# Will this change to a Trainium2 kernel pass its check?

The kernel runs 3 model parts in a row (f5, fnetb, gmlpl) on the 8 cores of one Trainium2 chip. It is written with Tile and Bass and kept as a source tree under src/, which a build step joins into one file. The check builds it, runs it in the instruction-level simulator with the race detector on, and compares the outputs with a reference. The source before the change passes.

## The change

~~~diff
--- a/src/f5/attend.py
+++ b/src/f5/attend.py
@@ -4,84 +4,111 @@
 from src.f5.proj import split
 from src.f5.qkv import values
 UNITS = [(h, th) for h in range(2) for th in range(2)]
-def maxima(k, unit, m, ring):
-    (h, th), nc = unit, k.nc
-    cut = slice(HALF * th + 128 * m, HALF * th + 128 * m + 128)
-    for j in range(2):
-        ps = ring.next()[:, 0, :HALF]
-        nc.tensor.matmul(ps, lhsT=k[f"f5.q{h}"][:, cut], rhs=k[f"f5.k{h}"][:, HALF * j : HALF * j + HALF], start=True, stop=True)
-        nc.vector.tensor_reduce(out=k["f5.max"][:, 2 * h + th, m, j : j + 1], in_=ps, axis=AX.X, op=ALU.max)
-def row(k, unit, ring):
-    (h, th), nc = unit, k.nc
-    at = 2 * h + th
-    nc.vector.tensor_reduce(out=k["f5.maxb"][:, at, :], in_=k["f5.max"][:, at, :, :], axis=AX.X, op=ALU.max)
-    ps = ring.next()
-    for m in range(3):
-        nc.tensor.matmul(
-            ps[64:65, 0, 128 * m : 128 * m + 128], lhsT=k["f5.maxb"][:, at, m : m + 1], rhs=k["c.idb"][:], start=True, stop=True
-        )
-    nc.scalar.copy(out=k[f"f5.q{h}"][64:65, HALF * th : HALF * th + HALF], in_=ps[64:65, 0, :HALF])
-def scores(k, unit, r, ring):
-    (h, th), nc = unit, k.nc
-    ps = ring.next()
-    for j in range(2):
-        keys = k[f"f5.k{h}"][:, 128 * (r + j) : 128 * (r + j) + 128]
-        nc.tensor.matmul(ps[:, j, :HALF], lhsT=keys, rhs=k[f"f5.q{h}"][:, HALF * th : HALF * th + HALF], start=True, stop=True)
-    k.tables.activate(k[f"f5.p{th}"][:, r : r + 2, :], ps[:, :, :HALF], ACT.Exp, scale=SCALE)
-def mix(k, unit, r, acc):
-    h, th = unit
-    for j in range(2):
-        k.nc.tensor.matmul(
-            acc, lhsT=k["f5.v"][:, r + j, h, :], rhs=k[f"f5.p{th}"][:, r + j, :], start=r + j == 0, stop=r + j == TILES - 1
-        )
-def halves(unit, acc):
-    return (acc[64 * x : 64 * x + 64, :] for x in ((0, 1) if unit[0] == 0 else (1, 0)))
-def place(unit):
-    h, th = unit
-    return slice(64 * h, 64 * h + 64), slice(HALF * th, HALF * th + HALF)
-def invert(k, unit, acc, step):
-    rec = k["f5.sum"][place(unit)]
-    if step == 0:
-        k.tables.activate(rec, [*halves(unit, acc)][1], ACT.Ln)
-    else:
-        k.tables.activate(rec, rec, ACT.Exp, scale=-1.0)
-def normalize(k, unit, acc):
-    at = place(unit)
-    k.nc.vector.tensor_tensor(out=k["f5.mix"][at], in0=[*halves(unit, acc)][0], in1=k["f5.sum"][at], op=ALU.mult)
+class Steps:
+    def __init__(self, k):
+        self.k, self.pipe = k, k.pipe
+        self.small = [k.arena.bank(b) for b in (0, 1)]
+        self.wide = [k.arena.bank(b, 2) for b in (4, 6)]
+        self.accs = [k.arena.bank(b) for b in (2, 3)]
+        self.free = {}
+        self.turns = [0, 0]
+        self.top, self.row_done, self.weighed, self.inverse = {}, {}, {}, {}
+    def tiles(self):
+        names = [f"f5.{n}{h}" for n in "qkp" for h in range(2)] + ["f5.v", "f5.max", "f5.maxb", "f5.sum", "f5.mix", "c.idb"]
+        return [*(self.k[n] for n in names), *self.small, *self.wide, *self.accs]
+    def bank(self, ring, which):
+        i = self.turns[which] % len(ring)
+        self.turns[which] += 1
+        self.pipe.wait("pe", self.free.get((which, i)))
+        return ring[i], (which, i)
+    def maxima(self, unit, m):
+        (h, th), k, pipe = unit, self.k, self.pipe
+        cut = slice(HALF * th + 128 * m, HALF * th + 128 * m + 128)
+        for j in range(2):
+            ps, key = self.bank(self.small, 0)
+            keys = k[f"f5.k{h}"][:, HALF * j : HALF * j + HALF]
+            pipe.wait("dve", pipe.mark("pe", k.nc.tensor.matmul(ps[:, 0, :HALF], lhsT=k[f"f5.q{h}"][:, cut], rhs=keys, start=True, stop=True)))
+            out = k["f5.max"][:, 2 * h + th, m, j : j + 1]
+            self.free[key] = self.top[unit] = pipe.mark("dve", k.nc.vector.tensor_reduce(out=out, in_=ps[:, 0, :HALF], axis=AX.X, op=ALU.max))
+    def row(self, unit):
+        (h, th), k, pipe = unit, self.k, self.pipe
+        at = 2 * h + th
+        pipe.wait("dve", self.top[unit])
+        small = k.nc.vector.tensor_reduce(out=k["f5.maxb"][:, at, :], in_=k["f5.max"][:, at, :, :], axis=AX.X, op=ALU.max)
+        ps, key = self.bank(self.small, 0)
+        pipe.wait("pe", pipe.mark("dve", small))
+        for m in range(3):
+            out = ps[64:65, 0, 128 * m : 128 * m + 128]
+            last = k.nc.tensor.matmul(out, lhsT=k["f5.maxb"][:, at, m : m + 1], rhs=k["c.idb"][:], start=True, stop=True)
+        pipe.wait("act", pipe.mark("pe", last))
+        copy = k.nc.scalar.copy(out=k[f"f5.q{h}"][64:65, HALF * th : HALF * th + HALF], in_=ps[64:65, 0, :HALF])
+        self.free[key] = self.row_done[unit] = pipe.mark("act", copy)
+    def scores(self, unit, r):
+        (h, th), k, pipe = unit, self.k, self.pipe
+        ps, key = self.bank(self.wide, 1)
+        pipe.wait("pe", self.row_done[unit])
+        for j in range(2):
+            keys = k[f"f5.k{h}"][:, 128 * (r + j) : 128 * (r + j) + 128]
+            last = k.nc.tensor.matmul(ps[:, j, :HALF], lhsT=keys, rhs=k[f"f5.q{h}"][:, HALF * th : HALF * th + HALF], start=True, stop=True)
+        pipe.wait("act", pipe.mark("pe", last), self.free.get(("p", th, r)))
+        exp = k.tables.activate(k[f"f5.p{th}"][:, r : r + 2, :], ps[:, :, :HALF], ACT.Exp, scale=SCALE)
+        self.free[key] = self.weighed[unit, r] = pipe.mark("act", exp)
+    def mix(self, unit, r):
+        (h, th), k, at = unit, self.k, 2 * unit[0] + unit[1]
+        self.pipe.wait("pe", self.weighed[unit, r], self.free.get(("acc", at % 2)) if r == 0 else None)
+        for j in range(2):
+            last = k.nc.tensor.matmul(
+                self.accs[at % 2][:, 0, :HALF], lhsT=k["f5.v"][:, r + j, h, :], rhs=k[f"f5.p{th}"][:, r + j, :],
+                start=r + j == 0, stop=r + j == TILES - 1,
+            )
+        self.free["p", th, r] = self.pipe.mark("pe", last)
+    def place(self, unit):
+        (h, th), acc = unit, self.accs[(2 * unit[0] + unit[1]) % 2][:, 0, :HALF]
+        at = slice(64 * h, 64 * h + 64), slice(HALF * th, HALF * th + HALF)
+        return at, acc[64 * h : 64 * h + 64, :], acc[64 - 64 * h : 128 - 64 * h, :]
+    def invert(self, unit, step):
+        k, pipe, (at, _, sums) = self.k, self.pipe, self.place(unit)
+        rec = k["f5.sum"][at]
+        pipe.wait("act", self.free["p", unit[1], 4] if step == 0 else self.inverse[unit])
+        inst = k.tables.activate(rec, sums, ACT.Ln) if step == 0 else k.tables.activate(rec, rec, ACT.Exp, scale=-1.0)
+        self.inverse[unit] = pipe.mark("act", inst)
+    def normalize(self, unit):
+        k, (at, values, _) = self.k, self.place(unit)
+        self.pipe.wait("dve", self.inverse[unit])
+        inst = k.nc.vector.tensor_tensor(out=k["f5.mix"][at], in0=values, in1=k["f5.sum"][at], op=ALU.mult)
+        self.free["acc", (2 * unit[0] + unit[1]) % 2] = self.pipe.mark("dve", inst)
+def prologue(k):
+    split(k)
+    ring = BankRing(k.arena, (2, 3, 6, 7))
+    for m in range(2, TILES):
+        values(k, m, ring)
 def run(k):
-    small, wide = BankRing(k.arena, (0, 1)), BankRing(k.arena, (4, 6), 2)
+    prologue(k)
+    steps = Steps(k)
     tiles = [(unit, m) for unit in UNITS for m in range(3)]
-    def ahead(i):
-        if i < len(tiles):
-            maxima(k, *tiles[i], small)
-    accs, steps, rest = {}, [(u, r) for u in range(4) for r in range(3)], BankRing(k.arena, (2, 3))
-    split(k)
-    for i in range(3):
-        ahead(i)
-        if i < 2:
-            values(k, 2 + i, rest)
-    row(k, UNITS[0], small)
-    values(k, 4, rest)
-    values(k, 5, rest)
-    ahead(3)
-    for i, (u, r) in enumerate(steps):
-        scores(k, UNITS[u], 2 * r, wide)
-        if r == 0:
-            accs[u] = k.arena.bank(2 + u % 2)[:, 0, :HALF]
-        ahead(4 + i)
-        if i:
-            v, s = steps[i - 1]
-            mix(k, UNITS[v], 2 * s, accs[v])
-        if r < 2 and u > 0:
-            invert(k, UNITS[u - 1], accs[u - 1], r)
-        if r == 1 and u < 3:
-            row(k, UNITS[u + 1], small)
-        if r == 2 and u > 0:
-            normalize(k, UNITS[u - 1], accs[u - 1])
-    mix(k, UNITS[3], 4, accs[3])
-    invert(k, UNITS[3], accs[3], 0)
-    invert(k, UNITS[3], accs[3], 1)
-    k.tables.swap(ACT.Sqrt)
-    normalize(k, UNITS[3], accs[3])
+    order = [(u, r) for u in range(4) for r in range(3)]
+    with k.pipe.section(steps.tiles()):
+        for tile in tiles[:3]:
+            steps.maxima(*tile)
+        steps.row(UNITS[0])
+        steps.maxima(*tiles[3])
+        for i, (u, r) in enumerate(order):
+            steps.scores(UNITS[u], 2 * r)
+            if 4 + i < len(tiles):
+                steps.maxima(*tiles[4 + i])
+            if i:
+                v, s = order[i - 1]
+                steps.mix(UNITS[v], 2 * s)
+            if u and r < 2:
+                steps.invert(UNITS[u - 1], r)
+            if r == 1 and u < 3:
+                steps.row(UNITS[u + 1])
+            if u and r == 2:
+                steps.normalize(UNITS[u - 1])
+        steps.mix(UNITS[3], 4)
+        steps.invert(UNITS[3], 0)
+        steps.invert(UNITS[3], 1)
+        k.tables.swap(ACT.Sqrt)
+        steps.normalize(UNITS[3])
     k.exchange.scatter([(k["f5.all"][:], k["f5.mix"][:], "R p (S t) -> S p R t")])
 
--- a/src/fnetb/norm.py
+++ b/src/fnetb/norm.py
@@ -7,7 +7,7 @@
     ps = k.arena.bank(5)[:, 0, :]
     nc.tensor.matmul(ps[:, 0:2], lhsT=k["c.avg"][:], rhs=st[:, 6:8], start=True, stop=True)
     nc.tensor.matmul(ps[:, 2:3], lhsT=k["c.dif"][:], rhs=st[:, 6:7], start=True, stop=True)
-    warm(k, 2.5, 7)
+    warm(k, 1.1, 7)
     nc.vector.tensor_copy(out=st[:, 9:11], in_=ps[:, 1:3])
     nc.vector.scalar_tensor_tensor(
         out=st[:, 11:12], in0=st[:, 10:11], scalar=st[:, 10:11], in1=st[:, 9:10], op0=ALU.mult, op1=ALU.add
--- a/src/gmlpl/inner.py
+++ b/src/gmlpl/inner.py
@@ -45,5 +45,4 @@
         accumulate(k, ps, [(W_U.view(k, t, 128 * m, 128), k["g.hT"][:, t, :]) for t in range(KD)])
         k.tables.activate(k["g.uT"][:, m, :], ps, ACT.Gelu_apprx_tanh, bias=column(k, "b_in0", m))
     k.tables.swap(ACT.Sqrt)
-    warm(k, 4.0, 4)
 
--- a/src/gmlpl/plan.py
+++ b/src/gmlpl/plan.py
@@ -8,9 +8,9 @@
     Slot("g.cols", (128, N_ROWS), F32, "fb.down0", "g.out"),
     Slot("g.wp", (128, 2, 256), BF16, "f5.proj", "fb.mix1"),
     Slot("g.wpT", (128, 2, 256), BF16, "fb.down0", "g.out"),
-    Slot("g.small", (1, 1024), F32, "f5.proj", "fb.mix1"),
-    Slot("g.smallb", (1, 1024), BF16, "f5.proj", "fb.mix1"),
-    Slot("g.ones", (128, 1), BF16, "fb.down0", "fb.mix1"),
+    Slot("g.small", (1, 1024), F32, "f5.proj", "g.in"),
+    Slot("g.smallb", (1, 1024), BF16, "f5.proj", "g.in"),
+    Slot("g.ones", (128, 1), BF16, "fb.down0", "g.in"),
     Slot("g.add", (128, KC, 256), F32, "fb.down0", "g.out"),
     Slot("g.bout", (128, 128), BF16, "f5.proj", "g.out"),
     Slot("g.x", (128, 2, 768), BF16, "fb.down0", "g.out"),
--- a/src/gmlpl/position.py
+++ b/src/gmlpl/position.py
@@ -15,11 +15,10 @@
         for s in range(2):
             transpose(k, ps[:, s, 128 * t : 128 * t + 128], wp[:, t, 128 * s : 128 * s + 128])
     nc.vector.tensor_copy(out=wpT[:], in_=ps)
-    added(k)
 def added(k):
     nc, small, raw = k.nc, k["g.small"], k["g.smallb"]
     nc.vector.memset(k["g.ones"][:], 1.0)
-    ps = k.arena.bank(5)
+    ps = k.arena.bank(3)
     for s in range(2):
         nc.tensor.matmul(ps[0:1, 0, :256], lhsT=k["g.ones"][:], rhs=k["g.wpT"][:, s, :], start=s == 0, stop=s == 1)
     nc.vector.tensor_copy(out=small[:, 768:1024], in_=ps[0:1, 0, :256])
@@ -27,7 +26,7 @@
     nc.vector.tensor_copy(out=small[:, 512:768], in_=raw[:, 512:768])
     ones = k["c.idf"][0:1, 0:1].broadcast_to([1, 128])
     for m in range(KC):
-        ps = k.arena.bank(7)
+        ps = k.arena.bank(m)
         nc.tensor.matmul(ps[:, 0, :256], lhsT=small[:, 128 * m : 128 * m + 128], rhs=small[:, 768:1024], start=True, stop=False)
         nc.tensor.matmul(ps[:, 0, :256], lhsT=ones, rhs=small[:, 512:768], start=False, stop=True)
         nc.vector.tensor_copy(out=k["g.add"][:, m, :], in_=ps[:, 0, :256])
--- a/src/schedule.py
+++ b/src/schedule.py
@@ -79,7 +79,7 @@
             fb_hand.again(k)
             k.exchange.ready(k["g.x"][:], k["fb.out"][:], k["f5.side"][:], k["f5.low"][:], sends=3)
             position.prepare(k)
-            warm(k, 3.0, 5)
+            warm(k, 3.5, 5)
         else:
             fb_norm.run(k, "b1", k["fb.x2"][:])
             fb_hand.leave(k)
@@ -94,6 +94,7 @@
     k.exchange.ready(k["g.parts"][:])
     outer.residual(k)
     inner.other_half(k)
+    position.added(k)
     outer.gate(k)
     outer.project(k)
     k.exchange.ready(k["g.out"][:])
~~~

## Review

Nothing has been read yet. The change moves f5 attention into a pipe section with explicit waits, extends g.small, g.smallb and g.ones from phase fb.mix1 to g.in, and moves position.added late. Which files does the source tree hold, so that the pipe, arena and phase code can be found?

~~~text
$ wc -l src/*
    1 src/NAME
  206 src/build.py
   72 src/common/arena.py
   11 src/common/bias.py
   46 src/common/consts.py
   20 src/common/ctx.py
   22 src/common/exchange.py
   18 src/common/norm.py
    4 src/common/order.py
   13 src/common/pe.py
   23 src/common/pipeline.py
    8 src/common/rows.py
   16 src/common/stream.py
   18 src/common/tables.py
   23 src/common/weights.py
   12 src/f5/angles.py
   86 src/f5/attend.py
   22 src/f5/config.py
   59 src/f5/ffn.py
   49 src/f5/front.py
    9 src/f5/hand.py
   30 src/f5/load.py
   26 src/f5/mod.py
   29 src/f5/norm1.py
   58 src/f5/plan.py
   28 src/f5/proj.py
   58 src/f5/qkv.py
   11 src/fnetb/config.py
   67 src/fnetb/ffn.py
   24 src/fnetb/hand.py
   37 src/fnetb/load.py
   31 src/fnetb/mix.py
   22 src/fnetb/norm.py
   28 src/fnetb/plan.py
   16 src/gmlpl/config.py
   48 src/gmlpl/inner.py
   24 src/gmlpl/load.py
   45 src/gmlpl/outer.py
   33 src/gmlpl/plan.py
   33 src/gmlpl/position.py
   14 src/main.py
  102 src/schedule.py
 1502 total
~~~

The file list gave src/common/pipeline.py 23 lines, the pipe that the changed attend.py uses as k.pipe. What does a section hand on at its exit, and what does wait do with the marks?

~~~text
$ cat -n src/common/pipeline.py | sed -n '1,23p'
1	from contextlib import contextmanager
2	ENGINES = {"pe": "tensor", "act": "scalar", "dve": "vector"}
3	class Pipeline:
4	    def __init__(self, k):
5	        self.k, self.count, self.seen = k, {}, {}
6	        self.sems = {e: k.tc.alloc_semaphore(f"pipe_{e}") for e in ENGINES}
7	    @contextmanager
8	    def section(self, tiles):
9	        done, self.count, self.seen = {}, dict.fromkeys(ENGINES, 0), {}
10	        with self.k.tc.tile_critical(done=done):
11	            yield
12	            for e, n in self.count.items():
13	                if n:
14	                    done[(self.sems[e], n)] = list(tiles)
15	    def mark(self, engine, inst):
16	        inst.then_inc(self.sems[engine], 1)
17	        self.count[engine] += 1
18	        return engine, self.count[engine]
19	    def wait(self, engine, *marks):
20	        for other, n in filter(None, marks):
21	            if self.seen.get((engine, other), 0) < n:
22	                getattr(self.k.nc, ENGINES[engine]).wait_ge(self.sems[other], n)
23	                self.seen[engine, other] = n
~~~

The file list gave src/common/arena.py 72 lines. How are slots placed, from which phase to which phase do they live, and how do bank() and BankRing hand out PSUM banks?

~~~text
$ cat -n src/common/arena.py | sed -n '1,72p'
1	import random
2	from dataclasses import dataclass
3	from concourse import mybir
4	F32, BF16 = mybir.dt.float32, mybir.dt.bfloat16
5	SBUF_BYTES = 206 * 1024
6	BANK_BYTES = 2048
7	WIDTH = {F32: 4, BF16: 2}
8	@dataclass(frozen=True)
9	class Slot:
10	    name: str
11	    shape: tuple
12	    dtype: object
13	    first: str
14	    last: str
15	    @property
16	    def nbytes(self):
17	        size = WIDTH[self.dtype]
18	        for n in self.shape[1:]:
19	            size *= n
20	        return -(-size // 32) * 32
21	def pack(slots, index):
22	    at, done = {}, []
23	    for s in slots:
24	        lo, hi = index[s.first], index[s.last]
25	        spot = 0
26	        for a, b in sorted((a, b) for a, b, i, j in done if i <= hi and lo <= j):
27	            if spot + s.nbytes <= a:
28	                break
29	            spot = max(spot, b)
30	        if spot + s.nbytes > SBUF_BYTES:
31	            return None
32	        at[s.name] = spot
33	        done.append((spot, spot + s.nbytes, lo, hi))
34	    return at
35	def place(slots, order):
36	    index = {stage: i for i, stage in enumerate(order)}
37	    for i, stage in enumerate(order):
38	        live = sum(s.nbytes for s in slots if index[s.first] <= i <= index[s.last])
39	        assert live <= SBUF_BYTES, f"{stage} needs {live} bytes of {SBUF_BYTES}"
40	    for seed in range(400):
41	        noise = random.Random(seed)
42	        span = {s.name: (index[s.last] - index[s.first] + 1) * (1 + (noise.random() if seed else 0)) for s in slots}
43	        at = pack(sorted(slots, key=lambda s: (-span[s.name], -s.nbytes)), index)
44	        if at:
45	            return at
46	    raise AssertionError("no packing found: shorten the life of some slots")
47	class Arena:
48	    def __init__(self, sbuf, psum, slots, order):
49	        self.sbuf, self.psum = sbuf, psum
50	        self.slots = {s.name: s for s in slots}
51	        assert len(self.slots) == len(slots), "two slots have the same name"
52	        self.at = place(slots, order)
53	        self.live = {}
54	    def __getitem__(self, name):
55	        if name not in self.live:
56	            self.live[name] = self.fresh(name)
57	        return self.live[name]
58	    def fresh(self, name):
59	        s, flat = self.slots[name], name.replace(".", "_")
60	        self.live[name] = self.sbuf.tile(list(s.shape), s.dtype, name=flat, tag=flat, offset=self.at[name])
61	        return self.live[name]
62	    def bank(self, first, count=1, dtype=F32):
63	        name = f"bank{first}_{count}_{'f' if dtype == F32 else 'h'}"
64	        shape = [128, count, BANK_BYTES // WIDTH[dtype]]
65	        return self.psum.tile(shape, dtype, name=name, tag=name, offset=first * BANK_BYTES)
66	class BankRing:
67	    def __init__(self, arena, firsts, count=1):
68	        self.arena, self.firsts, self.count, self.turn = arena, list(firsts), count, 0
69	    def next(self, dtype=F32):
70	        first = self.firsts[self.turn % len(self.firsts)]
71	        self.turn += 1
72	        return self.arena.bank(first, self.count, dtype)
~~~

The file list gave src/schedule.py 102 lines. In which order do phases, loads and computations run?

~~~text
$ cat -n src/schedule.py | sed -n '1,80p'
1	from concourse import mybir
2	from src.common import bias, consts, pipeline, stream
3	from src.common.arena import BF16, Arena, BankRing
4	from src.common.exchange import Exchange
5	from src.common.pe import warm
6	from src.common.tables import Tables
7	from src.f5 import attend, ffn, front, hand, load, plan, proj, qkv
8	from src.fnetb import ffn as fb_ffn
9	from src.fnetb import hand as fb_hand
10	from src.fnetb import load as fb_load
11	from src.fnetb import mix as fb_mix
12	from src.fnetb import norm as fb_norm
13	from src.fnetb import plan as fb_plan
14	from src.gmlpl import inner, outer, position
15	from src.gmlpl import load as g_load
16	from src.gmlpl import plan as g_plan
17	ORDER = ["start", "f5.front", "f5.qkv", "f5.attend", "f5.proj", "f5.up", "f5.down", "f5.hand"]
18	ORDER += [f"fb.{stage}{n}" for n in range(2) for stage in ("mix", "up", "down")] + ["g.in", "g.out", "end"]
19	SLOTS = consts.SLOTS + bias.SLOTS + stream.SLOTS + plan.SLOTS + fb_plan.SLOTS + g_plan.SLOTS
20	ENGINES = {getattr(mybir.EngineType, name) for name in ("PE", "Activation", "DVE", "Pool", "SP")}
21	def run(k):
22	    with k.tc.sbuf_pool(name="arena", bufs=1) as sbuf, k.tc.psum_pool(name="banks", bufs=1) as psum:
23	        k.arena = Arena(sbuf, psum, SLOTS, ORDER)
24	        k.exchange, k.stream, k.tables, k.pipe = Exchange(k.tc), stream.Stream(k), Tables(k), pipeline.Pipeline(k)
25	        with k.tc.manual_schedule(engines=ENGINES):
26	            f5(k)
27	            fnetb(k)
28	            gmlpl(k)
29	def f5(k):
30	    consts.identity(k)
31	    load.first(k)
32	    k.exchange.ready(k["f5.modrows"][:])
33	    bias.clear(k)
34	    front.run(k)
35	    k.stream.pause(k["f5.modrows"][0:1, 0:1].bitcast(BF16))
36	    load.second(k)
37	    fb_load.cosines(k)
38	    load.biases(k)
39	    fb_load.biases(k)
40	    g_load.biases(k)
41	    load.small(k)
42	    qkv.run(k, BankRing(k.arena, range(7)))
43	    fb_load.rows(k)
44	    fb_load.vectors(k)
45	    attend.run(k)
46	    k.exchange.ready(k["fb.x0"][:], sends=2)
47	    proj.gate(k, 0, 0)
48	    proj.gate(k, 1, 2)
49	    warm(k, 2.5, 4)
50	    proj.run(k)
51	    k.stream.pause(k["f5.all"][0:1, 0, 0:1])
52	    fb_load.sines(k)
53	    fb_load.up(k, 0)
54	    fb_load.down(k, 0, 0)
55	    g_load.small(k)
56	    position.mask(k)
57	    ffn.run(k)
58	    fb_hand.enter(k)
59	    k.exchange.ready(k["fb.x1"][:], sends=2)
60	    fb_mix.prepare(k)
61	    fb_load.spread(k, 6)
62	    warm(k, 2.5, 5)
63	def fnetb(k):
64	    for n in range(2):
65	        fb_mix.run(k, n)
66	        k.stream.pause(k[f"fb.x{n}"][0:1, 0, 767:768])
67	        if n == 0:
68	            fb_load.down(k, 0, 1)
69	            fb_load.up(k, 1)
70	        else:
71	            fb_load.down(k, 1, 0)
72	            fb_load.down(k, 1, 1)
73	            g_load.weights(k)
74	        fb_norm.run(k, f"a{n}", k["fb.xa"][:], k["fb.res"][:], k["fb.bb"][:, n, :])
75	        fb_ffn.enter(k)
76	        fb_ffn.run(k, n)
77	        if n == 0:
78	            fb_norm.run(k, "b0", k["fb.x2"][:], k["fb.own"][:], k["fb.b_b0"][:])
79	            fb_hand.again(k)
80	            k.exchange.ready(k["g.x"][:], k["fb.out"][:], k["f5.side"][:], k["f5.low"][:], sends=3)
~~~

The change edits three slots of src/gmlpl/plan.py to end at g.in. Which other slots of the gmlpl plan are there and with which phases?

~~~text
$ cat -n src/gmlpl/plan.py | sed -n '1,33p'
1	from src.common.arena import BF16, F32, Slot
2	from src.gmlpl.config import CH, KC, KD, N_ROWS, W_OUT, W_U, W_V
3	SLOTS = [
4	    *W_U.slots("fb.mix1", "g.in"),
5	    *W_V.slots("fb.mix1", "g.in"),
6	    *W_OUT.slots("fb.mix1", "g.out"),
7	    Slot("g.rows", (32, 128), BF16, "f5.proj", "fb.mix1"),
8	    Slot("g.cols", (128, N_ROWS), F32, "fb.down0", "g.out"),
9	    Slot("g.wp", (128, 2, 256), BF16, "f5.proj", "fb.mix1"),
10	    Slot("g.wpT", (128, 2, 256), BF16, "fb.down0", "g.out"),
11	    Slot("g.small", (1, 1024), F32, "f5.proj", "fb.mix1"),
12	    Slot("g.smallb", (1, 1024), BF16, "f5.proj", "fb.mix1"),
13	    Slot("g.ones", (128, 1), BF16, "fb.down0", "fb.mix1"),
14	    Slot("g.add", (128, KC, 256), F32, "fb.down0", "g.out"),
15	    Slot("g.bout", (128, 128), BF16, "f5.proj", "g.out"),
16	    Slot("g.x", (128, 2, 768), BF16, "fb.down0", "g.out"),
17	    Slot("g.x8", (128, 2, 1024), BF16, "g.in", "g.out"),
18	    Slot("g.stat", (128, 2, 32), F32, "g.in", "g.out"),
19	    Slot("g.xn", (128, 2, 768), BF16, "g.in", "g.in"),
20	    Slot("g.hT", (128, KD, 256), BF16, "g.in", "g.in"),
21	    Slot("g.v", (128, 2, CH), F32, "g.in", "g.out"),
22	    Slot("g.uT", (128, KC, 256), BF16, "g.in", "g.out"),
23	    Slot("g.bn", (128, 2, 6), F32, "g.in", "g.in"),
24	    Slot("g.bns", (128, 2, 8, 6), F32, "fb.mix1", "g.out"),
25	    Slot("g.vn", (128, 2, CH), BF16, "g.out", "g.out"),
26	    Slot("g.side", (128, KC, 256), BF16, "g.out", "g.out"),
27	    Slot("g.gated", (128, KC, 256), BF16, "g.out", "g.out"),
28	    Slot("g.part", (128, 2, 1024), BF16, "g.out", "g.out"),
29	    Slot("g.parts", (128, 8, 2, 128), BF16, "fb.mix1", "g.out"),
30	    Slot("g.res", (128, 2, 128), F32, "g.out", "g.out"),
31	    Slot("g.y", (128, 2, 128), BF16, "g.out", "g.out"),
32	    Slot("g.out", (128, 2, 1024), BF16, "fb.mix1", "end"),
33	]
~~~

The change calls position.added between inner.other_half and outer.gate. Which tiles and banks does outer.py use, and where does it read g.add?

~~~text
$ cat -n src/gmlpl/outer.py | sed -n '1,45p'
1	import concourse.bass as bass
2	from src.common.ctx import ALU
3	from src.common.norm import center, rstd
4	from src.common.pe import accumulate, warm
5	from src.gmlpl.config import KC, W_OUT
6	from src.gmlpl.inner import column
7	def gate(k):
8	    nc, st = k.nc, k["g.stat"]
9	    for j in range(2):
10	        nc.vector.bn_aggr(out=st[:, j, 0:2], in_=k["g.bns"][:, j, :, :])
11	    rstd(k, st[:, :, 2:3], st[:, :, 1:2], k["c.eps"][:, 1:2])
12	    for j in range(2):
13	        center(k, k["g.vn"][:, j, :], k["g.v"][:, j, :], st[:, j, 0:1], st[:, j, 2:3])
14	    warm(k, 1.2, 7)
15	    for m in range(KC):
16	        ps = k.arena.bank(m)[:, 0, :256]
17	        accumulate(k, ps, [(k["g.vn"][:, j, 128 * m : 128 * m + 128], k["g.wpT"][:, j, :]) for j in range(2)])
18	        nc.vector.scalar_tensor_tensor(
19	            out=k["g.side"][:, m, :], in0=ps, scalar=column(k, "g_s0", m), in1=k["g.add"][:, m, :], op0=ALU.mult, op1=ALU.add
20	        )
21	        nc.vector.tensor_tensor(out=k["g.gated"][:, m, :], in0=k["g.side"][:, m, :], in1=k["g.uT"][:, m, :], op=ALU.mult)
22	def project(k):
23	    nc, part, banks = k.nc, k["g.part"], [k.arena.bank(3 + i)[:, 0, :] for i in range(4)]
24	    for m in range(KC):
25	        for i, ps in enumerate(banks):
26	            j, n = divmod(i, 2)
27	            lhs, rhs = k["g.gated"][:, m, 128 * j : 128 * j + 128], W_OUT.view(k, m, 512 * n, 512)
28	            nc.tensor.matmul(ps, lhsT=lhs, rhs=rhs, start=m == 0, stop=m == KC - 1)
29	    for i, ps in enumerate(banks):
30	        j, n = divmod(i, 2)
31	        copy = nc.vector.tensor_copy if n else nc.scalar.copy
32	        copy(out=part[:, j, 512 * n : 512 * n + 512], in_=ps)
33	    k.exchange.scatter([(k["g.parts"][:], part[:], "R p j (S c) -> S p R j c")])
34	def residual(k):
35	    nc, x, x8 = k.nc, k["g.x"], k["g.x8"]
36	    nc.gpsimd.tensor_copy(out=x8[:, :, 0:768], in_=x[:])
37	    nc.gpsimd.tensor_copy(out=x8[:, :, 768:1024], in_=x[:, :, 0:256])
38	    shift = k["g.bout"][:].unsqueeze(1).broadcast_to([128, 2, 128])
39	    nc.gpsimd.tensor_tensor(out=k["g.res"][:], in0=x8[:, :, bass.ds(nc.gpsimd.partition_id() * 128, 128)], in1=shift, op=ALU.add)
40	def finish(k):
41	    ps = k.arena.bank(7)[:, 0, :256]
42	    accumulate(k, ps, [(k["c.idb"][:], k["g.parts"][:, r, :, :]) for r in range(8)])
43	    k.nc.vector.tensor_tensor(out=k["g.y"][:], in0=ps.rearrange("p (j c) -> p j c", j=2), in1=k["g.res"][:], op=ALU.add)
44	    k.exchange.gather([(k["g.out"][:], k["g.y"][:], "R p j c -> S p j (R c)")])
45	    k.nc.sync.dma_start(out=k.outs[2].rearrange("(j p) c -> p j c", p=128), in_=k["g.out"][:])
~~~

Attend's waits rest on pipeline marks; residual, ahead of added, first touches g.res, a g.out slot that may share bytes with g.small, g.smallb or g.ones once they end at g.in. The packing decides this, since arena.py lines 21-45 sort by span and size. Which slots and sizes do the fnetb files declare, with which phases, as they may lie next to the gmlpl slots?

~~~text
$ grep -rnE 'Slot\(|\.slots\(|Weight\(|^[A-Z_]+ =|^[A-Z_, ]+ = ' src/fnetb
src/fnetb/config.py:2:T, D, H = 512, 768, 3072
src/fnetb/config.py:3:OWN, HALF = 64, 384
src/fnetb/config.py:4:KD, KH = D // 128, H // 128
src/fnetb/config.py:5:HH = H // 2
src/fnetb/config.py:6:W_COS = Matrix("fb.cosd", KD, D)
src/fnetb/config.py:7:W_SIN = Matrix("fb.sind", KD, D)
src/fnetb/config.py:8:W_UP = [Matrix(f"fb.wup{n}.", KD, H) for n in range(2)]
src/fnetb/config.py:9:W_DOWN = [Matrix(f"fb.wdown{n}.", KH, D) for n in range(2)]
src/fnetb/config.py:10:NORMS = ("a0", "b0", "a1", "b1")
src/fnetb/config.py:11:SHARDS = {}
src/fnetb/hand.py:1:BY_TOKEN = "R (j i) c -> S (R i) j c"
src/fnetb/plan.py:3:SLOTS = [
src/fnetb/plan.py:4:    *W_COS.slots("f5.qkv", "fb.mix1"),
src/fnetb/plan.py:5:    *W_SIN.slots("f5.proj", "fb.mix1"),
src/fnetb/plan.py:6:    Slot("fb.ct", (128, 512), BF16, "f5.attend", "f5.hand"),
src/fnetb/plan.py:7:    Slot("fb.cst", (128, 4, 128), BF16, "f5.down", "fb.mix1"),
src/fnetb/plan.py:8:    Slot("fb.vec", (2, 10, HALF), BF16, "f5.attend", "f5.hand"),
src/fnetb/plan.py:9:    *[Slot(f"fb.{v}_{n}", (128, HALF), BF16, "f5.down", "fb.down1") for v in "gb" for n in NORMS],
src/fnetb/plan.py:10:    *W_UP[0].slots("f5.proj", "fb.up0"),
src/fnetb/plan.py:11:    *W_DOWN[0].slots("f5.up", "fb.down0", "fb.mix0"),
src/fnetb/plan.py:12:    *W_UP[1].slots("fb.mix0", "fb.up1"),
src/fnetb/plan.py:13:    *W_DOWN[1].slots("fb.mix1", "fb.down1"),
src/fnetb/plan.py:14:    *[Slot(f"fb.x{n}", (128, 4, 768), BF16, first, last) for n, first, last in ((0, "f5.attend", "g.in"), (1, "f5.hand", "fb.mix1"))],
src/fnetb/plan.py:15:    Slot("fb.own", (128, HALF), F32, "f5.hand", "fb.mix1"),
src/fnetb/plan.py:16:    Slot("fb.ab", (128, KD, 128), BF16, "fb.mix0", "fb.mix1"),
src/fnetb/plan.py:17:    Slot("fb.z", (128, HALF), F32, "fb.mix0", "fb.down1"),
src/fnetb/plan.py:18:    Slot("fb.stat", (128, 16), F32, "fb.mix0", "fb.down1"),
src/fnetb/plan.py:19:    Slot("fb.xg", (128, HALF), F32, "fb.mix0", "fb.down1"),
src/fnetb/plan.py:20:    Slot("fb.xa", (128, HALF), BF16, "fb.mix0", "fb.down1"),
src/fnetb/plan.py:21:    Slot("fb.res", (128, HALF), F32, "fb.mix0", "fb.down1"),
src/fnetb/plan.py:22:    Slot("fb.bb", (128, 2, HALF), F32, "f5.down", "fb.down1"),
src/fnetb/plan.py:23:    Slot("fb.x1T", (128, 3, 128), BF16, "fb.mix0", "fb.up1"),
src/fnetb/plan.py:24:    Slot("fb.hid", (128, 3, 512), BF16, "fb.up0", "fb.up1"),
src/fnetb/plan.py:25:    Slot("fb.hidT", (128, 12, 128), BF16, "fb.up0", "fb.down1"),
src/fnetb/plan.py:26:    Slot("fb.x2", (128, HALF), BF16, "fb.down0", "g.in"),
src/fnetb/plan.py:27:    Slot("fb.out", (128, 2, 768), BF16, "fb.mix1", "g.out"),
src/fnetb/load.py:21:VECTORS = [f"{v}_{n}" for n in NORMS for v in "gb"] + ["bdown0", "bdown1"]
~~~

The packing also takes consts, bias and stream slots. Which slots do the common files declare, with sizes and phases?

~~~text
$ grep -rnE 'Slot\(|"start"|"end"|range\(|_SLOTS|^[A-Z_]+ =|preload|warm|pause|def |bank\(' src/common
src/common/norm.py:2:STEP = 512
src/common/norm.py:3:def moments(k, mv, raw, pieces):
src/common/norm.py:8:def rstd(k, out, var, eps, then=None):
src/common/norm.py:13:def center(k, out, x, mean, rs):
src/common/norm.py:15:def offset(k, out, mean, rs):
src/common/norm.py:17:def center_act(k, out, x, rs, off):
src/common/bias.py:2:ROWS = {}
src/common/bias.py:3:SLOTS = [Slot("c.bias", (128, 4096), BF16, "start", "end")]
src/common/bias.py:4:def clear(k):
src/common/bias.py:6:def load(k, name, row, at, vec, engine):
src/common/bias.py:9:def pair(k, name, tokens, first, count):
src/common/ctx.py:3:ACT = mybir.ActivationFunctionType
src/common/ctx.py:4:ALU = mybir.AluOpType
src/common/ctx.py:5:AX = mybir.AxisListType
src/common/ctx.py:6:CORES = 8
src/common/ctx.py:19:    def __getitem__(self, slot):
src/common/arena.py:5:SBUF_BYTES = 206 * 1024
src/common/arena.py:6:BANK_BYTES = 2048
src/common/arena.py:7:WIDTH = {F32: 4, BF16: 2}
src/common/arena.py:16:    def nbytes(self):
src/common/arena.py:21:def pack(slots, index):
src/common/arena.py:35:def place(slots, order):
src/common/arena.py:40:    for seed in range(400):
src/common/arena.py:48:    def __init__(self, sbuf, psum, slots, order):
src/common/arena.py:54:    def __getitem__(self, name):
src/common/arena.py:58:    def fresh(self, name):
src/common/arena.py:62:    def bank(self, first, count=1, dtype=F32):
src/common/arena.py:67:    def __init__(self, arena, firsts, count=1):
src/common/arena.py:69:    def next(self, dtype=F32):
src/common/arena.py:72:        return self.arena.bank(first, self.count, dtype)
src/common/stream.py:2:RING = 10
src/common/stream.py:3:SLOTS = [Slot("c.tick", (1, 16), BF16, "start", "end")]
src/common/stream.py:5:    def __init__(self, k):
src/common/stream.py:7:        self.sems = [k.tc.alloc_semaphore(f"load{i}") for i in range(RING)]
src/common/stream.py:8:    def load(self, slot, parts, queue=None):
src/common/stream.py:15:    def pause(self, arrived):
src/common/tables.py:2:SETS = {
src/common/tables.py:10:    def __init__(self, k):
src/common/tables.py:12:    def swap(self, func):
src/common/tables.py:15:            self.k.nc.scalar.preload_act_table_set(self.current)
(88 lines in all)
~~~

The gmlpl constants KC, KD, CH and the weight matrices enter the packing. What are their values and shapes in src/gmlpl/config.py?

~~~text
$ grep -rnE . src/gmlpl/config.py
1:from src.common.weights import Matrix
2:T, D, H = 256, 1024, 3072
3:CH = H // 8
4:KD = D // 128
5:KC = CH // 128
6:W_U = Matrix("g.wu", KD, CH)
7:W_V = Matrix("g.wv", KD, CH)
8:W_OUT = Matrix("g.wout", KC, D)
9:SHARDS = {
10:    "gmlpl_g_s0": (("core_a", "core_b", "hbm"),),
11:    "gmlpl_b_s0": (("core_a", "core_b", "hbm"),),
12:    "gmlpl_w_out0": (("core_a", "core_b", "hbm"), None),
13:    "gmlpl_b_out0": (("core_a", "core_b", "hbm"),),
14:}
15:ROWS = {"g_a0": (0, 8), "b_a0": (8, 8), "g_s0": (16, 3), "b_s0": (19, 3), "b_in0": (22, 3)}
16:N_ROWS = 25
~~~

For packing, g.res at g.out and g.small at f5.proj to g.in seem to meet: bytes depend on the consts. Which consts slots exist, with which sizes and phases?

~~~text
$ cat -n src/common/consts.py | sed -n '1,46p'
1	from src.common.arena import BF16, F32, Slot
2	from src.common.ctx import ALU
3	SLOTS = [
4	    Slot("c.idf", (128, 128), F32, "start", "end"),
5	    Slot("c.idb", (128, 128), BF16, "start", "end"),
6	    Slot("c.zero", (128, 512), BF16, "start", "end"),
7	    Slot("c.turn", (128, 128), BF16, "start", "f5.qkv"),
8	    Slot("c.eps", (128, 2), F32, "start", "end"),
9	    Slot("c.half", (2, 128), BF16, "start", "f5.hand"),
10	    Slot("c.avg", (128, 128), F32, "start", "end"),
11	    Slot("c.dif", (128, 128), F32, "start", "end"),
12	]
13	def band(nc, tile, shift, value):
14	    nc.gpsimd.affine_select(
15	        out=tile, in_=tile, compare_op=ALU.not_equal, fill=value, base=-shift, pattern=[[-1, tile.shape[1]]], channel_multiplier=1
16	    )
17	def identity(k):
18	    nc = k.nc
19	    nc.gpsimd.memset(k["c.idf"][:], 0.0)
20	    band(nc, k["c.idf"][:], 0, 1.0)
21	    nc.vector.tensor_copy(out=k["c.idb"][:], in_=k["c.idf"][:])
22	    nc.vector.memset(k["c.zero"][:], 0.0)
23	    for i, eps in enumerate((1e-6, 1e-5)):
24	        nc.vector.memset(k["c.eps"][:, i : i + 1], eps)
25	def rest(k):
26	    nc, turn = k.nc, k["c.turn"]
27	    nc.gpsimd.memset(turn[:], 0.0)
28	    view = turn[:].rearrange("p (j two) -> p j two", two=2)
29	    for odd, shift, value in ((0, 1, -1.0), (1, -1, 1.0)):
30	        nc.gpsimd.affine_select(
31	            out=view[:, :, odd], in_=view[:, :, odd], compare_op=ALU.not_equal, fill=value,
32	            base=-(shift + odd), pattern=[[-2, 64]], channel_multiplier=1,
33	        )
34	    halves(nc, k["c.avg"], k["c.dif"])
35	    half = k["c.half"]
36	    nc.gpsimd.memset(half[:], 1.0)
37	    for base, step, rise in ((0, 1, -64), (63, -1, 64)):
38	        nc.gpsimd.affine_select(
39	            out=half[:], in_=half[:], compare_op=ALU.is_ge, fill=0.0, base=base, pattern=[[step, 128]], channel_multiplier=rise
40	        )
41	def halves(nc, avg, dif):
42	    nc.gpsimd.memset(avg[:], 0.0)
43	    nc.gpsimd.memset(dif[:], 0.0)
44	    for shift in (0, 64, -64):
45	        band(nc, avg[:], shift, 0.5)
46	        band(nc, dif[:], shift, 0.5 if shift == 0 else -0.5)
~~~

If two tiles of the arena pool overlap by an explicit offset, the outcome depends on how Tile releases the older one. What do the docs say on offset, overlap, tags and release?

~~~text
$ grep -rnE 'offset=|overlap|released|manual_schedule|done=' docs
(library or docs, not printed)
~~~

The change to schedule.py puts residual before the new added. The grep pointed to docs 02-tile.md lines 48-61 (offsets). What happens to overlapping tiles?

~~~text
$ cat -n docs/trainium-docs/programming-models/02-tile.md | sed -n '46,68p'
(library or docs, not printed)
~~~

The offsets page showed that a first write waits for the last use of tiles written earlier there; seed 0 puts g.res at 20544-21568, inside g.small 17472-21568. The open question is what the check reports: do g.res and g.small, overlapping there, make a cycle?

## Verdict

1. The change puts attention in a done section, moves position.added behind residual and other_half, and ends g.small, g.smallb and g.ones at g.in.
2. Attention: inside the section, marks order bank reuse (free), q row 64 (row_done), weights p (weighed), accumulators (free acc) and f5.sum (inverse). The tiles list names what the steps access. No hole was found.
3. Banks 0-3 of added are allocated through Tile, which adds their waits.
4. Packing by arena.py lines 21-45, seed 0: start-to-end slots take 11072 bytes; fb.x0 ends at 17216, g.bout at 17472; g.small lies at 17472-21568, g.smallb at 21568-23616.
5. At g.out the bytes of fb.x0 and g.small are free again. g.part takes 11072-15168, g.vn 15168-16704, g.side 17472-19008, g.gated 19008-20544, and g.res (1024 bytes) 20544-21568: the last quarter of g.small, columns 768-1023.
6. Before, added ran in prepare, ahead of residual, so g.res waited for g.small. Now outer.py line 39 writes g.res first, and added first writes g.small afterwards. That write waits for the last use of g.res, in finish (line 43), which needs g.parts, hence g.add, hence g.small. This is a cycle.
7. Deadlock, likely refused at the build.

Forecast: deadlock.

## The check

~~~text
tile_stack_f5_fnetb_gmlpl.py: 40 modules, 1363 lines
E   concourse.bass_interp.DeadlockException: Deadlock detected!
E   Tile g_small_2415 (needed by I-2421, InstTensorCopy from src/gmlpl/position.py:24) is waiting for a slot of tag 'g_small' (without tag= or offset=, a tile's tag is its name) of pool 'arena' (bufs=1); live tiles on the bytes of that tag's free slots: g_res_2379.
E   If tiles on the same bytes must be live at the same time, give one of them other bytes, for example with offset= or a larger ring window.
Core 0 deadlocked waiting for tile slot g_small_2415 (space=SB, bytes=524288, tag=Some("g_small_arena_97")) in I-2421
(cores stuck: [0]; every core's waits and its program are in check.log)
1 failed
~~~

## Finding the cause

The run stopped at the build with the cycle of g_small against g_res that was asked about. The open question is whether ending the three late-used slots at g.out removes the cycle, and whether the moved added and the attention section then pass the check.

The message names g_small, needed by the copy at src/gmlpl/position.py line 24, which waits for the live tile g_res. The plan change ends g.small at g.in, and the packing may give its bytes to g.res, a g.out slot. The schedule change runs position.added after outer.residual, which has already written g.res. The first write of g.small must therefore wait for the last use of g.res in outer.finish, which needs g.parts, so outer.project and outer.gate, so g.add, which added computes from g.small. The g.small slot of src/gmlpl/plan.py has its last stage g.in, before g.out. g.smallb and g.ones are used by added at the same late point and carry the same too-early end.

~~~diff
--- a/src/gmlpl/plan.py
+++ b/src/gmlpl/plan.py
@@ -8,9 +8,9 @@
     Slot("g.cols", (128, N_ROWS), F32, "fb.down0", "g.out"),
     Slot("g.wp", (128, 2, 256), BF16, "f5.proj", "fb.mix1"),
     Slot("g.wpT", (128, 2, 256), BF16, "fb.down0", "g.out"),
-    Slot("g.small", (1, 1024), F32, "f5.proj", "g.in"),
-    Slot("g.smallb", (1, 1024), BF16, "f5.proj", "g.in"),
-    Slot("g.ones", (128, 1), BF16, "fb.down0", "g.in"),
+    Slot("g.small", (1, 1024), F32, "f5.proj", "g.out"),
+    Slot("g.smallb", (1, 1024), BF16, "f5.proj", "g.out"),
+    Slot("g.ones", (128, 1), BF16, "fb.down0", "g.out"),
     Slot("g.add", (128, KC, 256), F32, "fb.down0", "g.out"),
     Slot("g.bout", (128, 128), BF16, "f5.proj", "g.out"),
     Slot("g.x", (128, 2, 768), BF16, "fb.down0", "g.out"),
~~~

The packing likely still fits, since the three slots grow by one stage that is far from full. g.res then lies apart from g.small, g.smallb and g.ones, the cycle is gone, and the kernel likely builds and passes with the late added and the attention section kept.

~~~text
tile_stack_f5_fnetb_gmlpl.py: 40 modules, 1363 lines
Relative error of output 0 in the simulator: 2.487e-03
Relative error of output 1 in the simulator: 3.924e-03
Relative error of output 2 in the simulator: 5.605e-03
1 passed
~~~

## Why

In src/gmlpl/plan.py the change let g.small last to g.in, while src/schedule.py called position.added after outer.residual, which writes g.res, a g.out slot packed onto bytes of g.small. At the build, Tile's scheduler reported that g_small, needed by the copy at src/gmlpl/position.py line 24, waited for bytes on which g_res was live. g.res is last read in outer.finish, which also reads g.parts; those come through project and gate from g.add, which added computes from g.small, closing the cycle. With g.small, g.smallb and g.ones ending at g.out the check passed; the three moved together, so that run does not isolate g.small.

The source before called added ahead of residual, the passing version kept g.small through g.out, the stage of g.res, and the failing one did neither.

Read before the verdict: src/common/pipeline.py:1-23, src/common/arena.py:1-72, src/schedule.py:1-80, src/gmlpl/plan.py:1-33, src/gmlpl/outer.py:1-45, src/common/consts.py:1-46, docs/trainium-docs/programming-models/02-tile.md:46-68.
